# Will this change to a Trainium2 kernel pass its check?

The kernel runs 3 model parts in a row (nomic, lumina, bloom560) on the 8 cores of one Trainium2 chip. It is written with Tile and Bass and kept as a source tree under src/, which a build step joins into one file. The check builds it, runs it in the instruction-level simulator with the race detector on, and compares the outputs with a reference. The source before the change passes.

## The change

~~~diff
--- a/src/common/glu.py
+++ b/src/common/glu.py
@@ -24,17 +24,19 @@
     banks[1].give(mark)
     s.give(mark)
     return mark
-def first_tiles(core, banks, tiles, parts, silu):
+def first_tiles(core, banks, tiles, parts, silu, between=lambda: None):
     pe, at = core.nc.tensor, [0] * len(tiles)
     slots = [[banks.next(), banks.next()] for _ in tiles]
     for n, (marks, rhs, width, which) in enumerate(parts):
+        if n == 1:
+            between()
         early = marks if len(marks) == len(rhs) else ()
         for m in marks[len(early):]:
             m.wait(pe)
         for i in which:
             done = []
             for lhsT, bank in zip(tiles[i], slots[i]):
-                ps = (bank.view if at[i] else bank.take(pe))[:, at[i]:at[i] + width]
+                ps = bank.take(pe)[:, at[i]:at[i] + width]
                 for k, operands in enumerate(zip(lhsT, rhs)):
                     if early:
                         early[k].wait(pe)
--- a/src/lumina/ffn.py
+++ b/src/lumina/ffn.py
@@ -5,6 +5,7 @@
 from src.common.sems import Ring, Slot
 from src.common.topology import NEAR
 from src.lumina.config import BLOCK, EARLY, FT, KD, NEXT, PAIR
+from src.lumina.out_proj import OUT, TURNED
 class Units:
     def __init__(self, core):
         t = core.t
@@ -56,7 +57,7 @@
     t = core.t
     parts = [(marks, [t[name][:, k, :] for k in range(KD)], columns, tiles) for marks, name, columns, tiles in (
         (ready, "l_h2T_own", BLOCK, range(4)), ((came,), "l_h2T", BLOCK, range(4)), ((next_came,), "l_h2b", NEXT, range(2, 4)))]
-    first_tiles(core, core.banks.ring(4, 5, 6, 7, 0, 1, 2, 3), [_tile(core, units, m) for m in FIRST], parts, core.l_silu)
+    first_tiles(core, core.banks.ring(*TURNED, *OUT), [_tile(core, units, m) for m in FIRST], parts, core.l_silu)
     _spent(core, units, 2)
     _spent(core, units, 0)
 def hidden(core, units, tiles, between=lambda: None):
--- a/src/lumina/flow.py
+++ b/src/lumina/flow.py
@@ -51,7 +51,9 @@
     b_cache.values(core, core.now())
     att.guard(fork, [turned])
     gates = [partial(l_out.gate, core, k) for ks in l_att.ORDER for k in ks]
-    scaled = att.run(l_att.UNITS, valued, [[], gates[0:5], [], gates[5:10], gates[10:]], on_dve=(0, 2), late=(2, [turned]))
+    for f in gates[:3]:
+        f()
+    scaled = att.run(l_att.UNITS, valued, [[], gates[3:5], [], gates[5:9], gates[9:]], on_dve=(0, 2), late=(2, [turned]))
     arrived, attended = l_att.send(core, exchange, scaled), core.now()
     x2 = l_out.project(core, arrived)
     projected = core.pe.mark()
--- a/src/lumina/fold.py
+++ b/src/lumina/fold.py
@@ -5,9 +5,9 @@
 from src.lumina.config import KD, KX
 PARTS = ((slice(0, 2), PAIR, 0), (slice(0, 2), SINGLE, 256), (slice(2, 3), slice(0, 192), 384))
 class Fold:
-    FIRST = 4
-    def __init__(self, core, came):
-        self.core, self.came = core, came
+    FIRST = 5
+    def __init__(self, core):
+        self.core = core
         self.ring = Ring(Slot(core.t["l_fold"][:, i, :, :]) for i in range(2))
     def between(self, m):
         core = self.core
--- a/src/lumina/mod.py
+++ b/src/lumina/mod.py
@@ -2,19 +2,18 @@
 from src.lumina.config import KD, MODS
 def condition(core):
     return core.on_act(core.t["l_scond"][:, :], core.params.col("l_cond", 0, KD), "Silu", (core.params.ready,))
-def matvec(core, tiles, ready):
+def matvec(core, ps, ready):
     t, pe = core.t, core.nc.tensor
     core.stream.need(pe, "l_wmod")
     ready.wait(pe)
-    ps = core.banks.slot[6].take(pe)
-    for m in tiles:
+    for m in range(MODS):
         inst = accumulate(core, ps[:, m:m + 1], [(t["l_wmod"][:, k, 128 * m:128 * (m + 1)], t["l_scond"][:, k:k + 1]) for k in range(KD)])
     return core.pe.by(inst)
-def share(core, exchange, done):
+def share(core, exchange, bank, ps, done):
     t, v = core.t, core.nc.vector
     done.wait(v)
-    mark = core.dve.by(v.tensor_add(t["l_modc"][:, :], core.banks.slot[6].view[:, 0:MODS], core.params.col("l_b_mod", 0, MODS)))
-    core.banks.slot[6].give(mark)
+    mark = core.dve.by(v.tensor_add(t["l_modc"][:, :], ps[:, 0:MODS], core.params.col("l_b_mod", 0, MODS)))
+    bank.give(mark)
     def moves(r):
         return [(to, t["l_modT"][:, r, :], t["l_modc"][:, :]) for to in range(8)]
     return exchange.post("l_mod", moves, [mark])
--- a/src/nomic/ffn.py
+++ b/src/nomic/ffn.py
@@ -12,13 +12,13 @@
         dests.append((cols, lambda view, a=first, n=n: view.rearrange("p (i j) -> p i j", j=BLOCK)[:, :, a:a + n]))
     cols = slice(128 * m, 128 * (m + 1))
     return [*([t[name][:, k, cols] for k in range(KD)] for name in ("n_wg", "n_wu")), dests]
-def hidden(core, ready, came, between):
+def hidden(core, ready, came, waiting, between):
     t, pe = core.t, core.nc.tensor
     core.stream.need(pe, "n_wg", "n_wu")
     core.glu_banks = core.banks.ring(4, 5, 6, 7)
     silu = Ring(Slot(t["n_silu"][:, i, :]) for i in range(2))
     parts = [(marks, [t["n_x1T"][:, s, k, :] for k in range(KD)], BLOCK, range(FIRST)) for s, marks in enumerate((ready, (came,)))]
-    mark = first_tiles(core, core.banks.ring(4, 5, 6, 7, 0, 1, 2, 3), [_tile(core, m) for m in range(FIRST)], parts, silu)
+    mark = first_tiles(core, core.banks.ring(4, 5, 6, 7, 0, 1, 2, 3), [_tile(core, m) for m in range(FIRST)], parts, silu, lambda: waiting(core.banks.slot[3]))
     rhs = [t["n_x1T"][:, :, k, :] for k in range(KD)]
     for m in range(FIRST, FT):
         mark = tile(core, *_tile(core, m)[:2], rhs, UNIT, silu, _tile(core, m)[2])
--- a/src/nomic/flow.py
+++ b/src/nomic/flow.py
@@ -91,7 +91,7 @@
     small(core)
     l_in.modulation(core)
     att.guard(fork, [])
-    arrived = n_att.send(core, exchange, att.run(n_att.UNITS, [valued], on_dve=range(5)))
+    arrived = n_att.send(core, exchange, att.run(n_att.UNITS, [valued], on_dve=range(4)))
     core.stream.quiet(arrived[-1])
     l_in.projections(core)
     tiles = n_out.begin(core, arrived)
@@ -99,9 +99,7 @@
     core.params.ready.wait(act)
     scond = l_mod.condition(core)
     core.pin_table()
-    l_mod.matvec(core, range(5), scond)
     tiles = n_out.project(core, tiles, arrived)
-    product = l_mod.matvec(core, range(5, 9), scond)
     marks = n_out.normalize(core, tiles)
     came = n_out.send(core, exchange, marks)
     core.stream.quiet(came)
@@ -109,9 +107,11 @@
     l_in.tables(core)
     core.l_units = l_ffn.Units(core)
     core.l_units.fetch([("d", 0), ("d", 1), ("g", 1)], core.now())
-    mod_came = l_mod.share(core, exchange, product)
     x1 = n_out.natural(core)
-    fold = l_fold.Fold(core, mod_came)
+    fold = l_fold.Fold(core)
+    def modulate(bank):
+        columns = bank.view[:, UNIT:]
+        fold.came = l_mod.share(core, exchange, bank, columns, l_mod.matvec(core, columns, scond))
     def between(m):
         fold.between(m)
         if m == 8:
@@ -122,7 +122,7 @@
             l_prep.turn(core, core.banks.ring(0, 1), core.l_spread)
         if m == 11:
             core.l_bounded = l_bound.decide(core, core.banks.slot[2], core.l_bounded)
-    hid = n_ffn.hidden(core, marks, came, between)
+    hid = n_ffn.hidden(core, marks, came, modulate, between)
     b_cache.load_keys(core, [core.pe.mark()])
     fed = core.pe.mark()
     main_came = n_ffn.sibling(core, exchange, hid)
~~~

## Review

The diff changes first_tiles in src/common/glu.py: each part now calls bank.take(pe) instead of reusing bank.view, and a between callback runs before the second part. This read, from that hunk, asks how slots, give and the accumulate groups of first_tiles look in full.

~~~text
$ cat -n src/common/glu.py | sed -n '1,70p'
1	from src.common.mm import accumulate
2	def tile(core, gate, up, rhs, width, silu, dests, between=lambda: None):
3	    pe = core.nc.tensor
4	    banks, done = [core.glu_banks.next(), core.glu_banks.next()], []
5	    for bank, weights in zip(banks, (gate, up)):
6	        ps = bank.take(pe)[:, 0:width]
7	        shaped = ps if len(rhs[0].shape) == 2 else ps.rearrange("p (a b) -> p a b", b=rhs[0].shape[-1])
8	        pairs = list(zip(weights, rhs))
9	        half = len(pairs) // 2
10	        accumulate(core, shaped, pairs[:half], stop=False)
11	        between()
12	        done.append(core.pe.by(accumulate(core, shaped, pairs[half:], start=False)))
13	        between()
14	    return _activate(core, banks, done, width, silu, dests)
15	def _activate(core, banks, done, width, silu, dests):
16	    v, s = core.nc.vector, silu.next()
17	    s.take(core.nc.scalar)
18	    act = core.on_act(s.view[:, 0:width], banks[0].view[:, 0:width], "Silu", (done[0],))
19	    banks[0].give(act)
20	    done[1].wait(v)
21	    act.wait(v)
22	    for out, pick in dests:
23	        mark = core.dve.by(v.tensor_mul(out, pick(s.view[:, 0:width]), pick(banks[1].view[:, 0:width])))
24	    banks[1].give(mark)
25	    s.give(mark)
26	    return mark
27	def first_tiles(core, banks, tiles, parts, silu):
28	    pe, at = core.nc.tensor, [0] * len(tiles)
29	    slots = [[banks.next(), banks.next()] for _ in tiles]
30	    for n, (marks, rhs, width, which) in enumerate(parts):
31	        early = marks if len(marks) == len(rhs) else ()
32	        for m in marks[len(early):]:
33	            m.wait(pe)
34	        for i in which:
35	            done = []
36	            for lhsT, bank in zip(tiles[i], slots[i]):
37	                ps = (bank.view if at[i] else bank.take(pe))[:, at[i]:at[i] + width]
38	                for k, operands in enumerate(zip(lhsT, rhs)):
39	                    if early:
40	                        early[k].wait(pe)
41	                    inst = accumulate(core, ps, [operands], start=k == 0, stop=k == len(rhs) - 1)
42	                done.append(core.pe.by(inst))
43	            at[i] += width
44	            if not any(i in later for *_, later in parts[n + 1:]):
45	                mark = _activate(core, slots[i], done, at[i], silu, tiles[i][2])
46	    return mark
47	def two_halves(core, bank, rows, lhsT, weights, out, gate=None):
48	    pe, v = core.nc.tensor, core.nc.vector
49	    ps = bank.take(pe)
50	    halves = [(ps[32 * j:32 * j + rows, :], weights(slice(512 * j, 512 * (j + 1)))) for j in range(2)]
51	    for k, a in enumerate(lhsT):
52	        for half, w in halves:
53	            accumulate(core, half, [(a, w[k])], start=k == 0, stop=k == len(lhsT) - 1)
54	    core.pe.by(core.last_matmul).wait(v)
55	    for j, (half, _) in enumerate(halves):
56	        cols = slice(512 * j, 512 * (j + 1))
57	        if gate is None:
58	            mark = core.dve.by(v.tensor_copy(out[:, cols], half))
59	        else:
60	            mark = core.dve.by(v.tensor_mul(out[:, cols], half, gate[32 * j:32 * j + rows, cols]))
61	    bank.give(mark)
62	    return mark
63	def copy_out(core, on_act, out, ps, done):
64	    if on_act:
65	        return core.on_act(out, ps, "Copy", (done,))
66	    done.wait(core.nc.vector)
67	    return core.dve.by(core.nc.vector.tensor_copy(out, ps))
~~~

The lines showed a bank taken once per tile, then reused through bank.view until _activate gives banks[0] and banks[1] at lines 19 and 24; the new take would run per part. This grep, from the take and give in that read, asks where Slot, take and give are defined.

~~~text
$ grep -rnE 'class (Slot|Ring|Banks)|def (take|give|next|ring|mark|by|wait|view|on_act)\b|\.banks\b|TURNED|OUT\b|first_tiles|banks\.slot' src
src/bloom/plan.py:4:from src.common.stages import B_ATT, B_FFN, END, L_ATT, L_FFN, L_OUT, L_QKV, N_FIN, N_PREP
src/bloom/plan.py:12:    a.take("b_wu", [128, KD, 128 * FT], BF16, (L_OUT, END))
src/bloom/attention.py:3:from src.common.banks import half_words
src/bloom/cache.py:1:from src.common.banks import half_words
src/schedule.py:27:    done.setdefault((end.count.sem, end.n), []).extend([*others, core.banks.all[:, :]])
src/common/params.py:1:from src.common.banks import half_words
src/common/stages.py:1:(N_PREP, N_QKV, N_ATT, N_OUT, N_FFN, N_FIN, L_QKV, L_ATT, L_OUT, L_FFN, L_FIN, B_ATT, B_FFN, END) = range(14)
src/common/arena.py:21:    def take(self, name, shape, dtype, life=None):
src/common/core.py:3:from src.common.banks import Banks
src/common/core.py:14:        self.banks = Banks(nc)
src/common/core.py:43:    def on_act(self, out, in_, func="Copy", after=(), **kw):
src/common/banks.py:5:class Banks:
src/common/banks.py:9:    def ring(self, *numbers):
src/common/attention.py:3:from src.common.banks import BANK
src/common/attention.py:14:        self.core, self.name, self.unit, self.keys, self.firsts, self.banks = core, name, unit, keys, firsts, products
src/common/attention.py:33:        wide, rows = core.banks.wide(*self.firsts), Ring(Slot(core.banks.slot[b].view) for b in self.banks)
src/common/attention.py:34:        for slot, b in zip(rows.slots, self.banks):
src/common/attention.py:35:            slot.give(*core.banks.slot[b].owed)
src/common/attention.py:62:        self.wide = self.core.banks.wide(*self.firsts)
src/common/attention.py:75:        self.core.banks.unwide(self.wide)
src/common/attention.py:92:        bank = core.banks.slot[self.banks[u % 2]]
src/common/attention.py:103:        bank, done, w = core.banks.slot[self.banks[u % 2]], self.products.pop(u), self.unit
src/common/sems.py:4:    def wait(self, eng):
src/common/sems.py:11:    def by(self, inst, step=1):
src/common/sems.py:15:    def mark(self):
src/common/sems.py:17:    def wait(self, eng, n):
src/common/sems.py:22:class Slot:
src/common/sems.py:25:    def take(self, *engs):
src/common/sems.py:30:    def give(self, *marks):
src/common/sems.py:32:class Ring:
src/common/sems.py:35:    def next(self):
src/common/glu.py:27:def first_tiles(core, banks, tiles, parts, silu):
src/nomic/flow.py:40:    core.warm(core.banks.slot[4], 16)
src/nomic/flow.py:42:    prep.turn_x(core, core.banks.ring(5, 6, 7, 3))
src/nomic/flow.py:47:    lengths = n_bound.Lengths(core, core.t["n_squares_at"], core.banks.slot[4])
src/nomic/flow.py:48:    rope = Rope(core, core.t["n_rope_at"], UNIT, "halves", core.banks.ring(0, 1), core.banks.ring(2), lengths=lengths)
src/nomic/flow.py:53:    core.warm(core.banks.slot[4], 5)
src/nomic/flow.py:56:    prep.turn_tables(core, core.banks.ring(2, 3), 0, ready[0])
src/nomic/flow.py:62:    vring, tiles = core.banks.ring(3, 5, 7), iter(range(10))
src/nomic/flow.py:70:            prep.turn_tables(core, core.banks.ring(6, 7), 1, ready[1])
(100 lines in all)
~~~

Slot.take and give lie at src/common/sems.py lines 22 to 31, but their bodies were not shown by that grep. This read asks whether a second take without a give waits on anything, and what give leaves owed when modulate gives bank slot 3 between two parts.

~~~text
$ cat -n src/common/sems.py | sed -n '1,45p'
1	class Mark:
2	    def __init__(self, count, n):
3	        self.count, self.n = count, n
4	    def wait(self, eng):
5	        self.count.wait(eng, self.n)
6	class Count:
7	    every = []
8	    def __init__(self, tc, name):
9	        self.name, self.sem, self.n, self.passed = name, tc.alloc_semaphore(name), 0, {}
10	        Count.every.append(self)
11	    def by(self, inst, step=1):
12	        inst.then_inc(self.sem, step)
13	        self.n += step
14	        return Mark(self, self.n)
15	    def mark(self):
16	        return Mark(self, self.n)
17	    def wait(self, eng, n):
18	        key = str(eng.engine)
19	        if n > self.passed.get(key, 0):
20	            eng.wait_ge(self.sem, n)
21	            self.passed[key] = n
22	class Slot:
23	    def __init__(self, view):
24	        self.view, self.owed = view, []
25	    def take(self, *engs):
26	        for mark in self.owed:
27	            for eng in engs:
28	                mark.wait(eng)
29	        return self.view
30	    def give(self, *marks):
31	        self.owed = list(marks)
32	class Ring:
33	    def __init__(self, slots):
34	        self.slots, self.turn = list(slots), 0
35	    def next(self):
36	        slot = self.slots[self.turn % len(self.slots)]
37	        self.turn += 1
38	        return slot
~~~

sems.py shows take waits for each owed mark and give replaces the list, so a repeated take in glu.py adds no wait unless a give intervened; bank 3 gets one from share. This read, from the modulate hunk of the diff, asks in what order src/nomic/flow.py places projections, condition, hidden and the exchanges.

~~~text
$ cat -n src/nomic/flow.py | sed -n '66,145p'
66	        if i == 0:
67	            lengths.sums(1)
68	        rope.run(job, 1)
69	        if i == 0:
70	            prep.turn_tables(core, core.banks.ring(6, 7), 1, ready[1])
71	            core.act.mark().wait(v)
72	        if i == 1:
73	            n_bound.stretch(core)
74	        if i % 2 == 0:
75	            n_qkv.value(core, vring, next(tiles))
76	        lengths.sums(1)
77	    n_qkv.value(core, vring, next(tiles))
78	    lengths.sums()
79	    longest = lengths.longest()
80	    turned = rope.flush()
81	    n_qkv.value(core, vring, next(tiles))
82	    decided = n_bound.decide(core, core.banks.slot[6], [longest])
83	    for kt in tiles:
84	        valued = n_qkv.value(core, vring, kt)
85	    turned.wait(pe)
86	    came.left.wait(v)
87	    core.padded.wait(pe)
88	    fork = Fork(core, core.t["n_bound"]["flag"][:, :], [decided])
89	    free = [*core.now(), came.left]
90	    n_in.up(core, free)
91	    small(core)
92	    l_in.modulation(core)
93	    att.guard(fork, [])
94	    arrived = n_att.send(core, exchange, att.run(n_att.UNITS, [valued], on_dve=range(5)))
95	    core.stream.quiet(arrived[-1])
96	    l_in.projections(core)
97	    tiles = n_out.begin(core, arrived)
98	    core.params.turn(core.banks.slot[4])
99	    core.params.ready.wait(act)
100	    scond = l_mod.condition(core)
101	    core.pin_table()
102	    l_mod.matvec(core, range(5), scond)
103	    tiles = n_out.project(core, tiles, arrived)
104	    product = l_mod.matvec(core, range(5, 9), scond)
105	    marks = n_out.normalize(core, tiles)
106	    came = n_out.send(core, exchange, marks)
107	    core.stream.quiet(came)
108	    n_in.down(core, free)
109	    l_in.tables(core)
110	    core.l_units = l_ffn.Units(core)
111	    core.l_units.fetch([("d", 0), ("d", 1), ("g", 1)], core.now())
112	    mod_came = l_mod.share(core, exchange, product)
113	    x1 = n_out.natural(core)
114	    fold = l_fold.Fold(core, mod_came)
115	    def between(m):
116	        fold.between(m)
117	        if m == 8:
118	            core.l_bounded = l_bound.stretch(core)
119	            core.l_bounded.wait(v)
120	            core.l_spread = l_prep.spread(core)
121	        if m == 10:
122	            l_prep.turn(core, core.banks.ring(0, 1), core.l_spread)
123	        if m == 11:
124	            core.l_bounded = l_bound.decide(core, core.banks.slot[2], core.l_bounded)
125	    hid = n_ffn.hidden(core, marks, came, between)
126	    b_cache.load_keys(core, [core.pe.mark()])
127	    fed = core.pe.mark()
128	    main_came = n_ffn.sibling(core, exchange, hid)
129	    core.stream.quiet(main_came)
130	    core.l_units.load(2, [fed])
131	    core.pin_table()
132	    x1.wait(pe)
133	    y_main = n_fin.normalize(core, 0, MAIN, "main", *n_ffn.own(core, "main", main_came))
134	    xn = l_hand.normalize(core, y_main)
135	    rests = [n_ffn.rests(core, 0)]
136	    l_fold.biases(core)
137	    own = l_hand.turn(core, (core.banks.slot[4], core.banks.slot[7]), xn)
138	    near = l_hand.share_near(core, exchange, own)
139	    rests.append(n_ffn.rests(core, 1))
140	    rest_came = n_ffn.share_rests(core, exchange, rests)
141	    far = l_hand.share_far(core, exchange, near)
142	    l_fold.keep_biases(core)
143	    banks, turned = core.banks.ring(2, 3, 4), []
144	    for two in range(8):
145	        turned.append(b_cache.turn(core, banks, two))
~~~

Line 111 of src/nomic/flow.py fetches unit weights behind core.now(), and both matvec reads of l_wmod, formerly lines 102 and 104, would now come after it. This grep, from the tiles named in the mod.py hunk and from Fold, asks where those tiles are placed, until which stage, and who uses them.

~~~text
$ grep -rnE 'l_wmod|l_scond|l_modc|l_modT|l_mod"|l_fold"|l_unit"|self\.came|OUT =|TURNED =|TURNED, OUT|^UNIT|^FIRST|^FT\b|ORDER =|def quiet|def need|def now|class Units|def gate\b|cond"|MODS =|BLOCK.*=' src
src/bloom/config.py:3:FT = FF // 8 // 128
src/common/core.py:28:    def now(self):
src/common/stream.py:21:    def quiet(self, *posts):
src/common/stream.py:23:    def need(self, eng, *names):
src/common/exchange.py:21:            assert self._even(), (self.came, self.own)
src/common/exchange.py:22:        count.n += max(self.came)
src/common/exchange.py:29:        self.came = [0] * RANKS
src/common/exchange.py:32:                self.came[to] += _ones([mask])
src/common/exchange.py:34:        return len(set(self.came) - {0}) == 1 and len(set(self.own) - {0}) == 1
src/common/exchange.py:54:        if not self.came[r]:
src/common/exchange.py:55:            pool.sem_inc(self.count.sem, max(self.came))
src/nomic/config.py:5:BLOCK = MAIN + REST
src/nomic/config.py:7:UNIT = 2 * BLOCK
src/nomic/config.py:8:FT = FF // 2 // 128
src/nomic/attention.py:18:UNITS = [(h, j) for j in range(2) for h in range(2)] + [(2, 0), (2, 1)]
src/nomic/ffn.py:6:FIRST = 4
src/nomic/out_proj.py:44:    ps = [half_words(b.take(pe))[:, 0:KD // 2 * BLOCK].rearrange("p (k c) -> p k c", c=BLOCK) for b in banks]
src/nomic/prep.py:39:        out = t["n_tabT"][:, r, 4 * BLOCK * side:4 * BLOCK * (side + 1)].rearrange("p (i j) -> p i j", j=BLOCK)
src/build.py:175:    def needs(a, b, seen):  # whether loading a needs b loaded first
src/lumina/handover.py:16:        ps = half_words(bank.take(pe))[:, 0:KX // 2 * BLOCK].rearrange("p (k c) -> p k c", c=BLOCK)
src/lumina/config.py:4:BLOCK, PAIR = 128, 256
src/lumina/config.py:6:UNIT = 512
src/lumina/config.py:7:FT = FF // 2 // 128
src/lumina/config.py:9:MODS = 9
src/lumina/inputs.py:6:    p.vector("l_cond", ins["lumina_cond"][0])
src/lumina/inputs.py:17:        core.stream.load("l_wmod", core.t["l_wmod"][:, k:k + 4, :], view[:, k:k + 4, :])
src/lumina/plan.py:18:    Region(core, P_MOD, P_TABLES, (N_PREP, N_OUT)).take("l_wmod", [128, KD, MODS * 128], BF16)
src/lumina/plan.py:26:    Region(core, P_WORK, S, (N_FFN, N_FFN)).take("l_fold", [128, 2, 3, 64 * HEADS], F32)
src/lumina/plan.py:49:    s.take("l_scond", [128, KD], BF16)
src/lumina/plan.py:50:    s.take("l_modc", [128, MODS], F32)
src/lumina/plan.py:51:    s.take("l_modT", [128, 8, MODS], F32)
src/lumina/mod.py:4:    return core.on_act(core.t["l_scond"][:, :], core.params.col("l_cond", 0, KD), "Silu", (core.params.ready,))
src/lumina/mod.py:7:    core.stream.need(pe, "l_wmod")
src/lumina/mod.py:11:        inst = accumulate(core, ps[:, m:m + 1], [(t["l_wmod"][:, k, 128 * m:128 * (m + 1)], t["l_scond"][:, k:k + 1]) for k in range(KD)])
src/lumina/mod.py:16:    mark = core.dve.by(v.tensor_add(t["l_modc"][:, :], core.banks.slot[6].view[:, 0:MODS], core.params.col("l_b_mod", 0, MODS)))
src/lumina/mod.py:19:        return [(to, t["l_modT"][:, r, :], t["l_modc"][:, :]) for to in range(8)]
src/lumina/mod.py:20:    return exchange.post("l_mod", moves, [mark])
src/lumina/mod.py:24:    flat = t["l_modT"][:, :, :].rearrange("p r m -> p (r m)")
src/lumina/fold.py:10:        self.core, self.came = core, came
src/lumina/fold.py:11:        self.ring = Ring(Slot(core.t["l_fold"][:, i, :, :]) for i in range(2))
(49 lines in all)
~~~

src/lumina/plan.py line 18 places l_wmod in Region P_MOD to P_TABLES with a life of N_PREP to N_OUT, and the diff leaves that while the matvec moves into the N_FFN first tiles. This read asks which later tiles take those bytes and from which stage.

~~~text
$ cat -n src/lumina/plan.py | sed -n '1,76p'
1	from src.common.arena import Region
2	from src.common.core import BF16, F32
3	from src.common.layout import END, F1, F2, FFN_STATE, KEYS, P, P_FOLDED, P_MOD, P_TABLES, P_WORK, S, W, WO
4	from src.common.norms import Moments
5	from src.common.stages import L_ATT, L_FFN, L_FIN, L_OUT, L_QKV, N_ATT, N_FFN, N_FIN, N_OUT, N_PREP, N_QKV
6	from src.lumina import bound
7	from src.lumina.config import BLOCK, D, EARLY, FT, HEADS, KD, KX, MODS, NEXT, PAIR, T
8	def place(core, low):
9	    w = Region(core, W, W + 9 * 6144, None)
10	    for i, first in enumerate((N_FFN, N_FFN, N_FIN, N_FIN, N_FIN, N_FIN, N_FFN, L_QKV, L_QKV)):
11	        w.take(f"l_kept{i}" if i < 2 else f"l_unit{i - 2}", [128, 3072], BF16, (first, L_FFN))
12	    w = Region(core, FFN_STATE + 18432, F2, (L_FFN, L_FFN))
13	    for i in range(7, 10):
14	        w.take(f"l_unit{i}", [128, 3072], BF16)
15	    Region(core, WO, F2, (L_QKV, L_OUT)).take("l_wo", [128, KD, D], BF16)
16	    Region(core, P, P_FOLDED, (N_PREP, N_FFN)).take("l_wraw", [128, 3, KD, 64 * HEADS], BF16)
17	    Region(core, P_FOLDED, P_MOD, (N_FFN, L_QKV)).take("l_wf", [128, KX, 3 * 64 * HEADS], BF16)
18	    Region(core, P_MOD, P_TABLES, (N_PREP, N_OUT)).take("l_wmod", [128, KD, MODS * 128], BF16)
19	    low.take("l_cs", [128, 2, T // 128, 32], BF16)
20	    e = Region(core, P_TABLES, S, (N_PREP, N_ATT))
21	    e.take("l_nat", [128, T // 128, 256], BF16, (N_PREP, N_FFN))
22	    Region(core, P_TABLES, S, (N_FIN, L_ATT)).take("l_m2", [128, D], BF16)
23	    e.life = (N_QKV, L_QKV)
24	    e.take("l_tabT", [128, 2, T], BF16)
25	    low.take("l_m5", [128, D], BF16)
26	    Region(core, P_WORK, S, (N_FFN, N_FFN)).take("l_fold", [128, 2, 3, 64 * HEADS], F32)
27	    Region(core, P_WORK, S, (N_FIN, N_FIN)).take("l_xn", [128, D // 2], BF16)
28	    Region(core, P_MOD, P_WORK, (N_FIN, L_QKV)).take("l_xnT", [128, 8, KX, BLOCK], BF16)
29	    core.t["l_rope_at"] = Region(core, P_WORK, P_TABLES, (L_QKV, L_QKV))
30	    at = W + 9 * 6144, F1 + 6144, P_WORK, P_WORK + 3072, P_WORK + 9216
31	    *core.t["l_probs_at"], core.t["l_sums_at"] = [Region(core, a, a + 2048, (L_ATT, L_ATT)) for a in at]
32	    o = Region(core, P_WORK, P_WORK + 10400, (L_OUT, L_OUT))
33	    o.take("l_xn2", [128, D], BF16)
34	    o.at += 3072
35	    Region(core, o.at, S, (L_FIN, L_FIN)).take("l_gated_y", [128, 512], F32)
36	    o.take("l_h2T_own", [128, KD, BLOCK], BF16, (L_OUT, L_FFN))
37	    e = Region(core, P + 16384, P_WORK, (L_OUT, L_FIN))
38	    e.take("l_h2b", [128, KD, NEXT], BF16)
39	    e.take("l_x2b", [128, 8, NEXT], F32)
40	    e.take("l_bparts", [128, 1024], BF16)
41	    e.take("b_oparts", [128, 1024], BF16)
42	    e.take("l_x2b_own", [128, 8, NEXT], F32)
43	    e.take("l_h2b_own", [128, KD, NEXT], BF16)
44	    e.life = (L_FFN, L_FIN)
45	    e.take("l_hidb", [128, EARLY, NEXT], BF16)
46	    e.take("l_silu", [128, 2, PAIR + NEXT], BF16)
47	    core.t["spare"] = e
48	    s = Region(core, S, END, (N_PREP, L_FIN))
49	    s.take("l_scond", [128, KD], BF16)
50	    s.take("l_modc", [128, MODS], F32)
51	    s.take("l_modT", [128, 8, MODS], F32)
52	    s.take("l_plus", [128, 2, KD], F32)
53	    s.take("l_modb", [128, 8 * MODS], BF16)
54	    s.take("l_bias", [128, 2, 3], F32)
55	    s.take("l_vbias", [1, 64 * HEADS], BF16)
56	    s.take("l_ones", [1, 128], BF16)
57	    core.t["l_mo"] = [Moments(s, f"l_mo{i}", 4) for i in range(2)]
58	    core.t["small"] = s
59	    bound.place(core, s)
60	    a = Region(core, F2, P, (L_QKV, L_ATT))
61	    a.take("l_KT", [128, HEADS, T], BF16)
62	    a.take("l_QT", [128, HEADS, T], BF16)
63	    a.take("l_V", [128, T // 128, HEADS, 128], BF16)
64	    a.life = (L_ATT, L_OUT)
65	    a.take("l_mixA", [128, T], BF16)
66	    a.take("l_mixB", [64, T], BF16)
67	    Region(core, F1 + 3072, WO, (L_QKV, L_OUT)).take("l_mixT", [128, KD, BLOCK], BF16)
68	    b = Region(core, F2, P, (L_OUT, L_FIN))
69	    b.take("l_x2", [128, D], F32)
70	    b.life = (L_OUT, L_FFN)
71	    b.take("l_h2T", [128, KD, BLOCK], BF16)
72	    b.take("l_H", [128, KD, PAIR + NEXT], BF16)
73	    g = Region(core, FFN_STATE, FFN_STATE + 18432, (L_FFN, L_FIN))
74	    g.take("l_rs", [128, D], BF16)
75	    g.take("l_y", [128, D], BF16)
76	    g.take("l_hidT", [128, FT, PAIR], BF16)
~~~

Line 26 of lumina/plan.py puts l_fold at P_WORK to S from N_FFN, which may meet bytes of l_wmod at P_MOD to P_TABLES; l_wmod's declared life ends at N_OUT. This read, from the Fold hunk, asks which engine writes l_fold, behind which wait, and what FIRST and came gate.

~~~text
$ cat -n src/lumina/fold.py | sed -n '1,70p'
1	from src.common.heads import PAIR, SINGLE
2	from src.common.mm import accumulate
3	from src.common.sems import Ring, Slot
4	from src.lumina import mod
5	from src.lumina.config import KD, KX
6	PARTS = ((slice(0, 2), PAIR, 0), (slice(0, 2), SINGLE, 256), (slice(2, 3), slice(0, 192), 384))
7	class Fold:
8	    FIRST = 4
9	    def __init__(self, core, came):
10	        self.core, self.came = core, came
11	        self.ring = Ring(Slot(core.t["l_fold"][:, i, :, :]) for i in range(2))
12	    def between(self, m):
13	        core = self.core
14	        if m == self.FIRST:
15	            core.mod_ready = mod.vectors(core, self.came)
16	            for eng in (core.nc.scalar, core.nc.vector):
17	                core.stream.need(eng, "l_wraw")
18	        if 0 < m - self.FIRST <= KX:
19	            self._weights(m - self.FIRST - 1)
20	    def _weights(self, k):
21	        core, t, v = self.core, self.core.t, self.core.nc.vector
22	        raw, plus = t["l_wraw"], t["l_plus"]
23	        tmp = self.ring.next()
24	        tmp.take(core.nc.scalar)
25	        mark = core.on_act(tmp.view, raw[:, :, KX + k, :], "Copy", (core.mod_ready,), scale=plus[:, 0, KX + k:KX + k + 1])
26	        mark.wait(v)
27	        for n, heads, at in PARTS:
28	            low, high = raw[:, n, k, heads], tmp.view[:, n, heads]
29	            out = t["l_wf"][:, k, at:at + (heads.stop - heads.start) * (n.stop - n.start)].rearrange("p (n c) -> p n c", n=n.stop - n.start)
30	            mark = core.dve.by(v.scalar_tensor_tensor(out, low, plus[:, 0, k:k + 1], high, core.alu.mult, core.alu.add))
31	        tmp.give(mark)
32	def biases(core):
33	    t, pe = core.t, core.nc.tensor
34	    raw, mod0 = t["l_wraw"], t["l_modb"]
35	    core.stream.need(pe, "l_wraw")
36	    core.mod_ready.wait(pe)
37	    ps = core.banks.slot[6].take(pe)
38	    for n in range(2):
39	        for rows, col, heads in ((slice(0, 128), n, PAIR), (slice(64 * n, 64 * (n + 1)), 2, SINGLE)):
40	            accumulate(core, ps[rows, col:col + 1], [(raw[:, n, k, heads], mod0[:, k:k + 1]) for k in range(KD)])
41	    accumulate(core, ps[0:1, 64:256], [(mod0[:, k:k + 1], raw[:, 2, k, :]) for k in range(KD)])
42	    core.biased = core.pe.by(core.last_matmul)
43	def keep_biases(core):
44	    t, v, ps = core.t, core.nc.vector, core.banks.slot[6].view
45	    core.biased.wait(v)
46	    gains = [core.params.col(f"l_gain{m}") for m in range(3)]
47	    mark = core.dve.by(v.tensor_copy(t["l_bias"][:, 0, :], ps[:, 0:3]))
48	    core.dve.by(v.tensor_copy(t["l_vbias"][:, :], ps[0:1, 64:256]))
49	    mark.wait(v)
50	    for m in range(3):
51	        last = core.dve.by(v.tensor_mul(t["l_bias"][:, 1, m:m + 1], t["l_bias"][:, 0, m:m + 1], gains[m]))
52	    core.banks.slot[6].give(last)
53	    last.wait(core.nc.scalar)
54	def gate_row(core, n):
55	    t, pe, q = core.t, core.nc.tensor, n % 3
56	    j, out = ((2, t["l_m2"]), (5, t["l_m5"]))[n // 3]
57	    bank = core.banks.slot[(5, 7)[n % 2]]
58	    ps = bank.take(pe)
59	    for i in range(4):
60	        col = KD * j + 4 * q + i
61	        lhsT = t["l_modb"][:, col:col + 1].to_broadcast([128, 128])
62	        inst = core.nc.tensor.matmul(ps[:, 128 * i:128 * (i + 1)], lhsT=lhsT, rhs=core.c["ident"], start=True, stop=True)
63	    bank.give(core.on_act(out[:, 512 * q:512 * (q + 1)], ps, "Copy", (core.pe.by(inst),)))
~~~

fold.py shows l_fold written at line 25 behind core.mod_ready, built from came at m == FIRST, and weights only up to m == FIRST + KX. This grep, from plan.py and fold.py, asks for the layout limits and other regions near P_MOD, and for the sizes FT, KX, FIRST and the bank lists.

~~~text
$ grep -rnE 'Region\([^)]*(P_MOD|P_WORK|P_TABLES|P_FOLDED|, END|, S,)|^(P|P_[A-Z]+|S|FF|FT|KD|KX|D|MAIN|REST|HEADS|FIRST|TURNED|OUT|ORDER|D, .*|.*P_MOD.*|.*P_WORK.*|TURNED.*|.*KX.*) = |between\(m|def gate|^from src.lumina.(out_proj|ffn)' src
src/bloom/config.py:2:KD = D // 128
src/bloom/config.py:3:FT = FF // 8 // 128
src/bloom/plan.py:10:    Region(core, P_WORK, P_WORK + 6144, (L_FFN, END)).take("b_wqkv", [128, 3, KD, 128], BF16)
src/bloom/plan.py:11:    a = Region(core, P_WORK + 9216, S, (L_FFN, END))
src/bloom/plan.py:16:    Region(core, F1, WO, (L_FFN, END)).take("b_wd", [128, FT, D], BF16)
src/bloom/plan.py:17:    c = Region(core, F2 + 6144 + 3072 + 6528, P, (L_FFN, END))
src/bloom/plan.py:48:    e = Region(core, F2 + 6144, F2 + 15744, (B_FFN, END))
src/schedule.py:10:from src.lumina.ffn import STORES
src/schedule.py:34:    region = Region(core, LOW, W, (N_PREP, END))
src/common/layout.py:2:P_FOLDED = P + 13824
src/common/layout.py:3:P_MOD = P_FOLDED + 6912
src/common/layout.py:4:P_WORK = P_MOD + 12288
src/common/layout.py:5:P_TABLES = P_MOD + 27648
src/nomic/config.py:2:KD = D // 128
src/nomic/config.py:3:HEADS = 3
src/nomic/config.py:8:FT = FF // 2 // 128
src/nomic/flow.py:115:    def between(m):
src/nomic/flow.py:116:        fold.between(m)
src/nomic/plan.py:12:    Region(core, P_FOLDED, P_MOD, (N_PREP, N_QKV)).take("n_wB", [128, KD, 128], BF16)
src/nomic/ffn.py:6:FIRST = 4
src/nomic/ffn.py:25:        between(m)
src/lumina/config.py:2:KD, KX = D // 128, D // 256
src/lumina/config.py:3:HEADS = 3
src/lumina/config.py:7:FT = FF // 2 // 128
src/lumina/plan.py:16:    Region(core, P, P_FOLDED, (N_PREP, N_FFN)).take("l_wraw", [128, 3, KD, 64 * HEADS], BF16)
src/lumina/plan.py:17:    Region(core, P_FOLDED, P_MOD, (N_FFN, L_QKV)).take("l_wf", [128, KX, 3 * 64 * HEADS], BF16)
src/lumina/plan.py:18:    Region(core, P_MOD, P_TABLES, (N_PREP, N_OUT)).take("l_wmod", [128, KD, MODS * 128], BF16)
src/lumina/plan.py:20:    e = Region(core, P_TABLES, S, (N_PREP, N_ATT))
src/lumina/plan.py:22:    Region(core, P_TABLES, S, (N_FIN, L_ATT)).take("l_m2", [128, D], BF16)
src/lumina/plan.py:26:    Region(core, P_WORK, S, (N_FFN, N_FFN)).take("l_fold", [128, 2, 3, 64 * HEADS], F32)
src/lumina/plan.py:27:    Region(core, P_WORK, S, (N_FIN, N_FIN)).take("l_xn", [128, D // 2], BF16)
src/lumina/plan.py:28:    Region(core, P_MOD, P_WORK, (N_FIN, L_QKV)).take("l_xnT", [128, 8, KX, BLOCK], BF16)
src/lumina/plan.py:29:    core.t["l_rope_at"] = Region(core, P_WORK, P_TABLES, (L_QKV, L_QKV))
src/lumina/plan.py:32:    o = Region(core, P_WORK, P_WORK + 10400, (L_OUT, L_OUT))
src/lumina/plan.py:35:    Region(core, o.at, S, (L_FIN, L_FIN)).take("l_gated_y", [128, 512], F32)
src/lumina/plan.py:37:    e = Region(core, P + 16384, P_WORK, (L_OUT, L_FIN))
src/lumina/plan.py:48:    s = Region(core, S, END, (N_PREP, L_FIN))
src/lumina/fold.py:54:def gate_row(core, n):
src/lumina/finish.py:3:from src.lumina.ffn import PIECES, STORES
src/lumina/attention.py:16:ORDER = (range(8, 12), range(4, 8), range(2, 4), range(2))
(42 lines in all)
~~~

layout.py lines 4 and 5 put P_WORK inside l_wmod's P_MOD to P_TABLES span, so l_fold, 4608 bytes from P_WORK, does overwrite a stretch in its middle; lumina/out_proj's TURNED, OUT and gate were not shown. This read, from the diff's import and gate hunks, asks which banks those name and what a gate takes and waits for.

~~~text
$ cat -n src/lumina/out_proj.py | sed -n '1,72p'
1	from src.common.banks import half_words
2	from src.common.mm import accumulate, strided, transposes
3	from src.common.norms import scaled, scales
4	from src.lumina.attention import ORDER
5	from src.lumina.config import BLOCK, D, EPS, KD, NEXT, QUARTER
6	OUT, TURNED = (0, 1, 4, 5), (6, 7, 2, 3)
7	def gate(core, k):
8	    wo, v = core.t["l_wo"], core.nc.vector
9	    core.stream.need(v, f"l_wo{k}")
10	    core.gated[k] = core.dve.by(v.tensor_mul(wo[:, k, :], wo[:, k, :], core.t["l_m2"][:, :]))
11	def project(core, arrived):
12	    t, pe, v = core.t, core.nc.tensor, core.nc.vector
13	    quarters = [slice(QUARTER * q, QUARTER * (q + 1)) for q in range(4)]
14	    banks = [core.banks.slot[b].take(pe)[:, 0:QUARTER] for b in OUT]
15	    for q, ps in enumerate(banks):
16	        at = QUARTER * q % (D // 2)
17	        accumulate(core, ps, [(core.c["ident"], t["n_y_main"][:, at:at + QUARTER])], stop=False)
18	    for came, ks in zip(arrived, ORDER[:-1]):
19	        for m in (came, core.gated[ks[-1]]):
20	            m.wait(pe)
21	        for ps, cols in zip(banks, quarters):
22	            accumulate(core, ps, [(t["l_mixT"][:, k, :], t["l_wo"][:, k, cols]) for k in ks], start=False, stop=False)
23	    for m in (arrived[-1], core.gated[ORDER[-1][-1]]):
24	        m.wait(pe)
25	    mo = t["l_mo"][1]
26	    for q, (ps, cols) in enumerate(zip(banks, quarters)):
27	        done = core.pe.by(accumulate(core, ps, [(t["l_mixT"][:, k, :], t["l_wo"][:, k, cols]) for k in ORDER[-1]], start=False))
28	        done.wait(v)
29	        core.dve.by(v.bn_stats(mo.raw[:, q, :], ps))
30	    return banks
31	def keep(core, arrived, banks):
32	    for m in arrived:
33	        m.left.wait(core.nc.scalar)
34	    for q, ps in enumerate(banks):
35	        bank = core.banks.slot[OUT[q]]
36	        bank.give(*bank.owed, core.on_act(core.t["l_x2"][:, QUARTER * q:QUARTER * (q + 1)], ps, "Copy"))
37	def normalize(core, banks):
38	    t, pe, v = core.t, core.nc.tensor, core.nc.vector
39	    mo, flat = t["l_mo"][1], t["l_modT"][:, :, :].rearrange("p r m -> p (r m)")
40	    core.dve.mark().wait(v)
41	    moved = scales(core, mo, 128, EPS, core.dve.by(v.bn_aggr(mo.mv[:, :], mo.raw[:, :, :])))
42	    turned, n = [], KD // 4
43	    for q, x2 in enumerate(banks):
44	        mark = scaled(core, mo, 128, t["l_xn2"][:, QUARTER * q:QUARTER * (q + 1)], x2, moved, q % 2)
45	        core.banks.slot[OUT[q]].give(mark)
46	        bank = core.banks.slot[TURNED[q]]
47	        ps = half_words(bank.take(pe))[:, 0:n * BLOCK].rearrange("p (k c) -> p k c", c=BLOCK)
48	        mark.wait(pe)
49	        turned.append((bank, ps, core.pe.by(transposes(core, [(ps[:, i, :], t["l_xn2"][:, 128 * (n * q + i):128 * (n * q + i + 1)]) for i in range(n)]))))
50	    marks = []
51	    for q, (bank, ps, done) in enumerate(turned):
52	        for i in range(n):
53	            k = n * q + i
54	            out, gain, bias = t["l_h2T_own"][:, k, :], t["l_plus"][:, 1, k:k + 1], flat[:, 3 * KD + k:3 * KD + k + 1]
55	            if q % 2:
56	                marks.append(core.on_act(out, ps[:, i, :], "Identity", (done, core.mod_ready), scale=gain, bias=bias))
57	            else:
58	                done.wait(v)
59	                marks.append(core.dve.by(v.tensor_scalar(out, ps[:, i, :], gain, bias, core.alu.mult, core.alu.add)))
60	        bank.give(marks[-1])
61	    return marks
62	def _from_first(dst, src):
63	    return lambda r: [(to, dst, src) for to in range(8)] if r == 0 else []
64	def share(core, exchange, marks):
65	    t, v = core.t, core.nc.vector
66	    last = [marks[KD * 3 // 4 - 1], marks[-1]]
67	    came = exchange.post("l_h2T", lambda r: [(r ^ 1, t["l_h2T"][:, :, :], t["l_h2T_own"][:, :, :])], last)
68	    for m in last:
69	        m.wait(v)
70	    narrow = core.dve.by(v.tensor_copy(t["l_h2b_own"][:, :, :], t["l_h2T_own"][:, :, 0:NEXT]))
71	    return came, exchange.post("l_h2b", _from_first(t["l_h2b"][:, :, :], t["l_h2b_own"][:, :, :]), [narrow])
72	def share_x2(core, exchange):
~~~

out_proj.py shows OUT and TURNED name eight distinct banks, and gate at line 10 reads l_m2 on the vector engine with no wait for the ACT write at fold.py line 63. This read, from the gates hunk, asks what orders l_m2 and l_wo before the first three gates, and when keep runs.

~~~text
$ cat -n src/lumina/flow.py | sed -n '18,92p'
18	    att = l_att.bound(core)
19	    fork = Fork(core, core.t["l_bound"]["flag"][:, :], [core.l_bounded])
20	    jobs = [[l_qkv.job(core, kind, chunk) for kind in ("single", "keys", "queries")] for chunk in range(2)]
21	    def value():
22	        valued.append(l_qkv.value(core, vring, next(tiles)))
23	    def begin(chunk, first, *marks):
24	        for ms in (first, marks):
25	            for m in ms:
26	                m.wait(pe)
27	            value()
28	        rope.flush()
29	        for job in jobs[chunk]:
30	            rope.open(job)
31	    begin(0, own, near[0])
32	    near[1].wait(pe)
33	    for job in jobs[0][:2]:
34	        rope.run(job)
35	        value()
36	    rope.run(jobs[0][2])
37	    begin(1, [far[0]])
38	    far[1].wait(pe)
39	    for i, job in enumerate(jobs[1]):
40	        rope.run(job)
41	        if i < 2:
42	            value()
43	    keyed = core.dve.mark()
44	    while len(valued) < 8:
45	        value()
46	    turned = rope.flush()
47	    for m in far:
48	        m.wait(v)
49	    for m in (core.l_padded, keyed):
50	        m.wait(pe)
51	    b_cache.values(core, core.now())
52	    att.guard(fork, [turned])
53	    gates = [partial(l_out.gate, core, k) for ks in l_att.ORDER for k in ks]
54	    scaled = att.run(l_att.UNITS, valued, [[], gates[0:5], [], gates[5:10], gates[10:]], on_dve=(0, 2), late=(2, [turned]))
55	    arrived, attended = l_att.send(core, exchange, scaled), core.now()
56	    x2 = l_out.project(core, arrived)
57	    projected = core.pe.mark()
58	    core.stream.quiet(*arrived)
59	    b_cache.up(core, attended)
60	    b_cache.down(core, [projected, y_came.left])
61	    marks = l_out.normalize(core, x2)
62	    came, next_came = l_out.share(core, exchange, marks)
63	    l_out.keep(core, arrived, x2)
64	    joined = l_out.join(core, came, next_came)
65	    b_att.prepare(core)
66	    core.stream.quiet(came, next_came)
67	    core.l_units.load(3, [projected])
68	    b_att.loads(core)
69	    b_cache.projections(core, [*core.now(), y_came.left])
70	    l_ffn.start(core)
71	    l_ffn.first(core, core.l_units, marks, came, next_came)
72	    x2_came = l_out.share_x2(core, exchange)
73	    joined.wait(pe)
74	    l_ffn.hidden(core, core.l_units, range(2, EARLY))
75	    parts_came = l_ffn.early(core, exchange, core.dve.mark())
76	    core.stream.quiet(parts_came)
77	    core.l_units.load(2)
78	    steps = bloom.layer(core, exchange, parts_came, x2_came)
79	    between = lambda: next(steps, None)
80	    hid = l_ffn.hidden(core, core.l_units, range(6, FT), between)
81	    hid.wait(pe)
82	    states, pieces = [], len(l_ffn.PIECES)
83	    for q in range(pieces):
84	        while len(states) < min(pieces, max(q + 2, 3)):
85	            states.append(l_ffn.sibling(core, exchange, len(states), between))
86	        l_fin.piece(core, exchange, *l_ffn.own(core, states[q], between))
87	    for _ in steps:
88	        pass
89	    b_out.total(core, core.b_came)
~~~

Lines 52 to 54 of lumina/flow.py set the gates after att.guard, and lines 63 and 71 show keep before first, but the read does not show what ordered l_m2. This grep, from gate's l_m2 and l_wo and from bank.view[:, UNIT:], asks who writes and loads those tiles, what follows gate_row, and the sizes behind nomic UNIT.

~~~text
$ grep -rnE 'gate_row|l_wo\b|l_wo\{|"l_m2"|core\.gated|core\.act\.mark\(\)|^(MAIN|REST|D|FF|T|EARLY)\b.* = |MAIN, REST|b_mod|def (load|need|quiet|vectors)|loads?\[|\.loaded' src
src/bloom/attention.py:13:def loads(core):
src/bloom/cache.py:7:def load_keys(core, after):
src/bloom/cache.py:36:def vectors(core):
src/common/params.py:24:    def load(self, others=()):
src/common/stream.py:6:    def load(self, name, out, in_, after=()):
src/common/stream.py:21:    def quiet(self, *posts):
src/common/stream.py:23:    def need(self, eng, *names):
src/common/consts.py:32:def load(core, region, epsilons, early):
src/nomic/config.py:1:T, D, FF, E = 1280, 768, 3072, 64
src/nomic/config.py:4:MAIN, REST = 128, 32
src/nomic/flow.py:21:from src.nomic.config import MAIN, REST, UNIT
src/nomic/flow.py:43:    came = prep.share_x(core, exchange, [core.dve.mark(), core.act.mark()])
src/nomic/flow.py:71:            core.act.mark().wait(v)
src/nomic/flow.py:147:            l_fold.gate_row(core, two)
src/nomic/inputs.py:3:from src.nomic.config import D, KD, MAIN, REST
src/nomic/finish.py:2:from src.nomic.config import D, EPS, MAIN, REST, block_of
src/nomic/ffn.py:4:from src.nomic.config import BLOCK, D, FT, KD, MAIN, REST, UNIT
src/nomic/ffn.py:10:    for first, n, at in ((0, MAIN, 0), (MAIN, REST, 2 * MAIN)):
src/nomic/out_proj.py:4:from src.nomic.config import BLOCK, D, EPS, KD, MAIN, REST
src/nomic/prep.py:3:from src.nomic.config import BLOCK, D, KD, MAIN, REST
src/build.py:158:def load(name):
src/build.py:175:    def needs(a, b, seen):  # whether loading a needs b loaded first
src/lumina/config.py:1:T, D, FF, E = 1024, 1536, 4096, 64
src/lumina/config.py:13:    "lumina_w_mod": (None, ABH), "lumina_b_mod": (ABH,),
src/lumina/inputs.py:4:def vectors(core):
src/lumina/inputs.py:7:    p.vector("l_b_mod", ins["lumina_b_mod"])
src/lumina/inputs.py:22:    def load(rows, k, first):
src/lumina/inputs.py:23:        core.stream.load(f"l_wo{k}", core.t["l_wo"][rows, k, :], core.ins["lumina_w_o"][bass.ds(first, rows.stop - rows.start), :], after)
src/lumina/plan.py:15:    Region(core, WO, F2, (L_QKV, L_OUT)).take("l_wo", [128, KD, D], BF16)
src/lumina/plan.py:22:    Region(core, P_TABLES, S, (N_FIN, L_ATT)).take("l_m2", [128, D], BF16)
src/lumina/mod.py:16:    mark = core.dve.by(v.tensor_add(t["l_modc"][:, :], core.banks.slot[6].view[:, 0:MODS], core.params.col("l_b_mod", 0, MODS)))
src/lumina/mod.py:21:def vectors(core, came):
src/lumina/fold.py:54:def gate_row(core, n):
src/lumina/fold.py:56:    j, out = ((2, t["l_m2"]), (5, t["l_m5"]))[n // 3]
src/lumina/ffn.py:16:    def load(self, count, after=()):
src/lumina/out_proj.py:8:    wo, v = core.t["l_wo"], core.nc.vector
src/lumina/out_proj.py:9:    core.stream.need(v, f"l_wo{k}")
src/lumina/out_proj.py:10:    core.gated[k] = core.dve.by(v.tensor_mul(wo[:, k, :], wo[:, k, :], core.t["l_m2"][:, :]))
src/lumina/out_proj.py:19:        for m in (came, core.gated[ks[-1]]):
src/lumina/out_proj.py:22:            accumulate(core, ps, [(t["l_mixT"][:, k, :], t["l_wo"][:, k, cols]) for k in ks], start=False, stop=False)
(43 lines in all)
~~~

nomic D 768, FF 3072, MAIN 128 and REST 32 give UNIT 320 and FT 12, so columns 320 to 511 of bank 3 are clear; gate_row precedes lumina at nomic/flow.py line 147. This read, from the att.run hunks, asks how on_dve and the gate lists order engines.

~~~text
$ cat -n src/common/attention.py | sed -n '50,129p'
50	                slot = rows.next()
51	                bank = slot.take(pe)
52	                for q in range(first, last):
53	                    at = 128 * (q - first)
54	                    inst = pe.matmul(bank[0:1, at:at + 128], lhsT=self.top[:, h, q:q + 1], rhs=core.c["ident"], start=True, stop=True)
55	                pes.by(inst).wait(act)
56	                out, in_ = self.QT[MAXROW, h, 128 * first:128 * last], bank[0:1, 0:128 * (last - first)]
57	                slot.give(acts.by(act.activation(out, in_, mybir.ActivationFunctionType.Copy)))
58	        acts.mark().wait(pe)
59	    def run(self, units, valued, beside=(), on_dve=(), late=((), ())):
60	        self.units, self.valued, self.on_dve, n = units, valued, on_dve, self.tiles // 2
61	        steps = [(u, s) for u in range(len(units)) for s in range(n)]
62	        self.wide = self.core.banks.wide(*self.firsts)
63	        for i in range(len(steps) + LAG + 2):
64	            if i < len(steps):
65	                for m in late[1] if steps[i] == (late[0], 0) else ():
66	                    m.wait(self.core.nc.tensor)
67	                self._scores(*steps[i])
68	            if LAG <= i < len(steps) + LAG:
69	                self._product(*steps[i - LAG])
70	            u, s = divmod(i - LAG - 1, n)
71	            if s == n - 1 and u >= 0:
72	                self._normalize(u)
73	                for f in beside[u] if u < len(beside) else ():
74	                    f()
75	        self.core.banks.unwide(self.wide)
76	        return self.scaled
77	    def _scores(self, u, s):
78	        core, (h, j) = self.core, self.units[u]
79	        slot = self.wide.next()
80	        pair = slot.take(core.nc.tensor)
81	        for b in range(2):
82	            kt = 2 * s + b
83	            inst = accumulate(core, pair[:, b, 0:self.unit], [(self.KT[:, h, 128 * kt:128 * (kt + 1)], self.QT[:, h, self.unit * j:self.unit * (j + 1)])])
84	        p, done = self.probs.next(), core.pe.by(inst)
85	        p.take(core.nc.scalar)
86	        mark = core.on_act(p.view[:, :, :], pair[:, :, 0:self.unit], "Exp", (done,), scale=SCALE)
87	        slot.give(mark)
88	        self.exps[u, s] = p, mark
89	    def _product(self, u, s):
90	        core, h = self.core, self.units[u][0]
91	        p, mark = self.exps.pop((u, s))
92	        bank = core.banks.slot[self.banks[u % 2]]
93	        ps = (bank.view if s else bank.take(core.nc.tensor))[:, 0:self.unit]
94	        for m in (*(() if u or s else self.valued), mark):
95	            m.wait(core.nc.tensor)
96	        for b in range(2):
97	            kt = 2 * s + b
98	            inst = core.nc.tensor.matmul(ps, lhsT=self.V[:, kt, h, :], rhs=p.view[:, b, :], start=kt == 0, stop=kt == self.tiles - 1)
99	        self.products[u] = core.pe.by(inst)
100	        p.give(self.products[u])
101	    def _normalize(self, u):
102	        core, v, (h, j) = self.core, self.core.nc.vector, self.units[u]
103	        bank, done, w = core.banks.slot[self.banks[u % 2]], self.products.pop(u), self.unit
104	        sums = self.sums.take(v if u in self.on_dve else core.nc.scalar)[:, :]
105	        if u in self.on_dve:
106	            done.wait(v)
107	            core.dve.by(v.reciprocal(sums, bank.view[64:128, 0:w])).wait(v)
108	        else:
109	            ln = core.on_act(sums, bank.view[64:128, 0:w], "Ln", (done,))
110	            core.on_act(sums, sums, "Exp", (ln,), scale=-1.0).wait(v)
111	        mark = core.dve.by(v.tensor_mul(self.dest(h, slice(w * j, w * (j + 1))), bank.view[0:64, 0:w], sums))
112	        bank.give(mark)
113	        self.sums.give(mark)
114	        self.scaled.append(mark)
~~~

The lines show on_dve chooses vector reciprocal or ACT Ln and Exp, with waits at lines 104 to 110, and beside lists run per unit after normalizing. Still unread are stream.py, inputs.py's after marks and nomic ffn's loop body. What does the check of the changed kernel report?

## Verdict

1. The change moves matvec between the two nomic first-tile parts, into bank 3 beside a live tile. Nomic UNIT is 2*(128+32)=320, so tile columns end at 320 and matvec writes 9 columns from 320: no overlap.
2. The DVE add reads bank 3 while the PE would write its second part there. share gives the add's mark; Slot.take (sems.py 25-29) now runs per part and waits for it. Other banks' owed marks repeat waits already met. _activate gives the slot later.
3. l_wmod's declared life ends at N_OUT, yet l_fold overlaps a stretch in its middle. l_fold is written at fold.py 25 behind mod_ready, built from came, whose post waits for the add and so for matvec. Closed on those lines, with mod.vectors' body unread.
4. Fold starts at 5: weights need m=6 to 11, KX is 6, nomic FT is 12, so the last tile serves the last one.
5. TURNED and OUT are eight distinct banks; order alone changes.
6. The first three gates precede att.run. l_m2 is written by ACT in gate_row; bank 5 or 7 passes its mark to the PE, and later DVE waits likely carry it. l_wo is awaited by need; its after marks are unread: open, low weight. All twelve gates stay before project.
7. Unit 4 on ACT follows attention.py 108-110, ordered by waits.
8. The stream counts for l_wmod and a cycle through the DVE remain unread; both likely hold. The heaviest risk is step 2, which closes.

Forecast: passes.

## The check

~~~text
tile_stack_nomic_lumina_bloom560.py: 54 modules, 2462 lines
Relative error of output 0 in the simulator: 4.432e-03
Relative error of output 1 in the simulator: 5.051e-03
Relative error of output 2 in the simulator: 6.641e-03
1 passed
~~~

## What the pass rests on

The run passed, with three outputs in tolerance. The wait that weighs most is bank.take(pe) at the second part, but the add's columns and the second part's columns differ. This grep asks whether the libraries treat a whole PSUM bank as one conflict.

~~~text
$ grep -rnE '(psum|PSUM).*(bank|race|conflict|collision|concurren)|(bank|race|conflict|collision).*(psum|PSUM)' docs
(library or docs, not printed)
~~~

This second grep asks whether the library sources themselves name a bank-wide check, collision or race between tensor engine writes and another engine's reads.

~~~text
$ grep -rnE '(psum|PSUM).*(race|conflict|collision|concurren|bank)|(race|conflict|collision|concurren).*(psum|PSUM|bank)' lib/concourse
(library or docs, not printed)
~~~

Both greps point to an answer: docs/trainium-docs/memories/02-psum.md line 11 speaks of a collision of two engines in one bank and quadrant, and lib/concourse/race_detector.pyi has a matching class. This read asks what that class reports and for which pairs of engines.

~~~text
$ cat -n lib/concourse/race_detector.pyi | sed -n '1,75p'
(library or docs, not printed)
~~~

race_detector.pyi shows a class for two engines in one PSUM bank and partition quadrant with nothing ordering them, bytes overlapping or not. Reads count too. This patch takes away the later take of first_tiles. Does the detector then name bank 3 between the DVE add and the second part's matmuls?

The safety rests on bank.take(pe) in the second part of first_tiles. In src/lumina/mod.py, share gives bank 3 with the mark of the DVE tensor_add that reads columns 320 to 328; the take in the second part makes the PE wait for that mark before it writes columns 160 to 319. With bank.view in later parts, the printed lines of first_tiles show the PE waiting just for came there, so the add and the matmuls share a bank unordered. The race detector should raise PsumBankConflict, although no bytes overlap.

~~~diff
--- a/src/common/glu.py
+++ b/src/common/glu.py
@@ -36,7 +36,7 @@
         for i in which:
             done = []
             for lhsT, bank in zip(tiles[i], slots[i]):
-                ps = bank.take(pe)[:, at[i]:at[i] + width]
+                ps = (bank.view if at[i] else bank.take(pe))[:, at[i]:at[i] + width]
                 for k, operands in enumerate(zip(lhsT, rhs)):
                     if early:
                         early[k].wait(pe)
~~~

The kernel should build, then the race detector should stop the run with PsumBankConflict, likely naming a PE matmul of first_tiles in src/common/glu.py and the DVE tensor_add of share in src/lumina/mod.py.

~~~text
tile_stack_nomic_lumina_bloom560.py: 54 modules, 2462 lines
E   concourse.bass_interp.WorkerRaceCondition: Worker process crashed during simulation: 2 (exit code 1), 4 (exit code 1), 5 (exit code 1)
E   Worker 2 raised bass_rust.PsumBankConflict: PSUM bank conflict (core 1): PE WRITE(psum_all) and the earlier DVE READ(psum_all) both use PSUM bank 3, partitions 0-31, and nothing orders them: the earlier instruction is DVE instruction #96 and engine PE is only synchronized with DVE instructions through #91. Two engines may not access one 2048-byte PSUM bank within the same 32-partition quadrant at the same time, reads included and whether or not their bytes overlap (here partitions 0-127 on DVE and 0-127 on PE): the bank is one single-ported RAM per partition and the hardware does not arbitrate. On trn2 the NEFF runs to completion and NRT reports TRAINIUM_NC_ERROR_TYPE_PSUM_COLLISION (NRT_EXEC_COMPLETED_WITH_ERR, code 1004), a colliding read can return corrupted data and a colliding Activation or DVE write is mostly dropped; measured for every pairing of a PE write, an Activation read or write and a DVE read or write in one block, clean across quadrants and across banks. Order the two with a semaphore wait, or put them on different banks. (neuron-cc's scheduler fences such pairs, 
E   Prior Instruction I-1597 : DVE TensorTensor wait:S[pe]>=132 out=[dt.float32@timed_kernel/l_modc_173_set:[[9, 128], [1, 9]]] in=[dt.float32@psum_all_set+1856:[[4096, 128], [1, 9]], dt.float32@timed_kernel/param_cols_288_set+24:[[128, 128], [1, 9]]] op=AluOpType.add  update:S[dve]++1 layer=timed_kernel
E   Current Instruction I-1660 :  PE Matmult out=[dt.float32@psum_all_set+1696:[[4096, 128], [1, 160]]] in=[dt.bfloat16@timed_kernel/n_x1T_115_set+960:[[1920, 128], [1, 160]], dt.bfloat16@timed_kernel/n_wu_100_set+384:[[9216, 128], [1, 128]]] start_tensor_calc=True stop_tensor_calc=False tile_size=(128, 128) tile_position=(0, 0)  layer=timed_kernel
E   Prior READ AP: PhysicalAccessPattern(ap=[[4096, 128], [1, 9]], offset=1856, dtype=dt.float32, dynamic_ap_info=None, memref='psum_all', memsetref='psum_all_set', shape_register=None, bass_ap=None)
E   Current WRITE AP: PhysicalAccessPattern(ap=[[4096, 128], [1, 160]], offset=1696, dtype=dt.float32, dynamic_ap_info=None, memref='psum_all', memsetref='psum_all_set', shape_register=None, bass_ap=None)
E   Prior Instruction Traceback:
E     File "test_sim_stack_nomic_lumina_bloom560.py", line 1161, in test_tile_stack_nomic_lumina_bloom560
E       _rtest()
E     File "test_sim_stack_nomic_lumina_bloom560.py", line 867, in test_tile_stack_nomic_lumina_bloom560
E       _ret = tile_stack_nomic_lumina_bloom560_kernel(tc, ins, outs)
E     File "src/main.py:8, in tile_stack_nomic_lumina_bloom560_kernel
E       schedule__run(tc, ins, outs)
E     File "src/schedule.py:44, in schedule__run
E       lumina_flow__layer(core, exchange, *nomic_flow__layer(core, exchange))
E     File "src/nomic/flow.py:125, in nomic_flow__layer
E       hid = nomic_ffn__hidden(core, marks, came, modulate, between)
E     File "src/nomic/ffn.py:21, in nomic_ffn__hidden
E       mark = common_glu__first_tiles(core, core.banks.ring(4, 5, 6, 7, 0, 1, 2, 3), [nomic_ffn___tile(core, m) for m in range(nomic_ffn__FIRST)], parts, silu, lambda: waiting(core.banks.slot[3]))
E     File "src/common/glu.py:32, in common_glu__first_tiles
E       between()
E     File "src/nomic/ffn.py:21, in <lambda>
E       mark = common_glu__first_tiles(core, core.banks.ring(4, 5, 6, 7, 0, 1, 2, 3), [nomic_ffn___tile(core, m) for m in range(nomic_ffn__FIRST)], parts, silu, lambda: waiting(core.banks.slot[3]))
E     File "src/nomic/flow.py:114, in modulate
E       fold.came = lumina_mod__share(core, exchange, bank, columns, lumina_mod__matvec(core, columns, scond))
E     File "src/lumina/mod.py:15, in lumina_mod__share
E       mark = core.dve.by(v.tensor_add(t["l_modc"][:, :], ps[:, 0:lumina_config__MODS], core.params.col("l_b_mod", 0, lumina_config__MODS)))
E   Current Instruction Traceback:
E     File "test_sim_stack_nomic_lumina_bloom560.py", line 1161, in test_tile_stack_nomic_lumina_bloom560
E       _rtest()
E     File "test_sim_stack_nomic_lumina_bloom560.py", line 867, in test_tile_stack_nomic_lumina_bloom560
E       _ret = tile_stack_nomic_lumina_bloom560_kernel(tc, ins, outs)
E     File "src/main.py:8, in tile_stack_nomic_lumina_bloom560_kernel
E       schedule__run(tc, ins, outs)
E     File "src/schedule.py:44, in schedule__run
E       lumina_flow__layer(core, exchange, *nomic_flow__layer(core, exchange))
E     File "src/nomic/flow.py:125, in nomic_flow__layer
E       hid = nomic_ffn__hidden(core, marks, came, modulate, between)
E     File "src/nomic/ffn.py:21, in nomic_ffn__hidden
E       mark = common_glu__first_tiles(core, core.banks.ring(4, 5, 6, 7, 0, 1, 2, 3), [nomic_ffn___tile(core, m) for m in range(nomic_ffn__FIRST)], parts, silu, lambda: waiting(core.banks.slot[3]))
...
E       inst = common_mm__accumulate(core, ps, [operands], start=k == 0, stop=k == len(rhs) - 1)
E     File "src/common/mm.py:4, in common_mm__accumulate
E       inst = core.nc.tensor.matmul(out, lhsT=lhsT, rhs=rhs, start=start and i == 0, stop=stop and i == last, **kw)
E   (The other workers' errors are in this exception's `raised`, and on stderr.)
1 failed
~~~

## Why

In src/lumina/mod.py, share's DVE tensor_add reads nine columns of bank 3 from column 320, and bank.give(mark) leaves its mark in owed. In src/common/glu.py, the changed first_tiles calls bank.take(pe) in each part, so the PE waits for that mark before the second part writes columns 160 to 319 of bank 3. With bank.view restored for later parts, the run ended in PsumBankConflict on bank 3: the PE was synchronized with DVE through #91, the read was #96. The runs do not isolate the change's other parts, such as the gates, l_wmod or on_dve. Carry away: later parts without a new take held before the change, with no other engine reading the bank between its parts; with a DVE read between, the run without the new take failed and the one with it passed, although the columns did not overlap.

Read before the verdict: src/common/glu.py:1-70, src/common/sems.py:1-45, src/nomic/flow.py:66-145, src/lumina/plan.py:1-76, src/lumina/fold.py:1-70, src/lumina/out_proj.py:1-72, src/lumina/flow.py:18-92, src/common/attention.py:50-129.
